# Will this change to a Trainium2 kernel pass its check?

The kernel runs 3 model parts in a row (whispd, granmoe, helium) on the 8 cores of one Trainium2 chip. It is written with Tile and Bass and kept as a source tree under src/, which a build step joins into one file. The check builds it, runs it in the instruction-level simulator with the race detector on, and compares the outputs with a reference. The source before the change passes.

## The change

~~~diff
--- a/src/schedule.py
+++ b/src/schedule.py
@@ -44,12 +44,9 @@
     cross_kv.turned(k, 0, index)
     cross_kv.lifted(k, 0)
     norms.first_gains(k)
+    qkv.seed(k)
+    biases.keys(k)
     norms.turn_in(k)
-    qkv.seed(k)
-    wait(k, k.pe, ("vec.values", 48))
-    for n in (0, 1):
-        biases.emit(k, n)
-        biases.copied(k, n)
     qkv.queries(k, index)
     qkv.keys(k, index)
     cross_kv.product_keys(k, 0, index)
@@ -60,9 +57,10 @@
     self_attn.scores(k)
     cross_kv.keys_copied(k, 0)
     self_attn.maxima(k)
-    consts.below_keys(k, 0, 6)
+    consts.below_keys(k, 0, 3)
     qkv.values(k, index)
     self_attn.rows(k)
+    biases.values(k)
     self_attn.shift(k)
     cross_kv.product_keys(k, 1, index)
     self_attn.mix(k)
@@ -84,11 +82,11 @@
         cross_kv.product_values(k, i, index)
         cross_kv.values_copied(k, i)
         if i == 2:
-            consts.below_keys(k, 6, 9)
+            consts.below_keys(k, 3, 7)
             out_proj.seed_x(k, index)
         if i == 3:
             cross_kv.piece(k, 0)
-            consts.below_keys(k, 9, 12)
+            consts.below_keys(k, 7, 12)
     norms.other_gains(k)
 def cross_attention(k, index):
     t = k.t
@@ -96,18 +94,18 @@
     cross_kv.product_values(k, 5, index)
     cross_q.seed(k)
     wait(k, k.pe, ("kv.vals", 5))
-    warm.spin(k, NORM, bank=3)
+    warm.spin(k, 6, bank=3)
     norms.before_cross(k)
     cross_kv.keys_copied(k, 5)
     cross_kv.values_copied(k, 5)
     cross_kv.piece(k, 1)
     cross_q.emit(k, index)
-    out_proj.seed_bias(k)
-    cross_attn.emit(k)
+    warm.spin(k, 8, bank=6)
+    cross_attn.emit(k, lambda: out_proj.seed_bias(k))
     cross_attn.finish(k)
     out_proj.gather(k, "heads2", t.mix_t2, t.mix_all2, ("cross.mix_t", 1))
     mlp.seed(k)
-    warm.spin(k, 18, bank=3)
+    warm.spin(k, 36, bank=3)
     granmoe_tokens.gain(k)
     fold.expert(k, 0, index)
     consts.emit_folds(k)
--- a/src/whispd/biases.py
+++ b/src/whispd/biases.py
@@ -2,19 +2,25 @@
 from src.common.matmul import row
 from src.common.order import wait
 from src.whispd.config import B_CK, B_CV, B_K, B_V, E
-def emit(k, n):
-    t, bank, ones = k.t, k.ps[(5, 6)[n]], k.t.ones
-    first_k, first_v = ((B_CK, B_CV), (B_K, B_V))[n]
-    for h in range(3):
-        at = E if h == 1 else 0
-        row(k.pe, bank[at : at + E, 192 + h : 193 + h], t.rows[0:1, first_k + h * E : first_k + h * E + E], ones[0:1, 0:1], opens=h < 2)
-    row(k.pe, bank[:, 0:192], ones[0:1, 0:128], t.rows[0:1, first_v : first_v + 192], opens=True).then_inc(k.sem("bias.pe"), 1)
-def copied(k, n):
-    t, bank = k.t, k.ps[(5, 6)[n]]
-    wait(k, k.dve, ("bias.pe", n + 1))
-    k.dve.tensor_copy(out=t.k_bias[0:E, n, 0:3:2], in_=bank[0:E, 192:195:2]).then_inc(k.sem("bias.dve"), 1)
-    k.dve.tensor_copy(out=t.k_bias[E : 2 * E, n, 1:2], in_=bank[E : 2 * E, 193:194]).then_inc(k.sem("bias.dve"), 1)
-    k.dve.tensor_copy(out=t.v_bias[:, n, :], in_=bank[:, 0:192]).then_inc(k.sem("bias.dve"), 1)
+def keys(k):
+    t, dve, bank = k.t, k.dve, k.ps[6]
+    for n, first in enumerate((B_CK, B_K)):
+        for h in range(3):
+            at, column = E if h == 1 else 0, 3 * n + h
+            last = row(k.pe, bank[at : at + E, column : column + 1], t.rows[0:1, first + h * E : first + h * E + E], t.ones[0:1, 0:1], opens=column < 2)
+    last.then_inc(k.sem("bias.pe"), 1)
+    wait(k, dve, ("bias.pe", 1))
+    by_head = bank[:, 0:6].rearrange("e (n h) -> e n h", n=2)
+    for some, heads in ((slice(0, E), slice(0, 3, 2)), (slice(E, 2 * E), slice(1, 2))):
+        dve.tensor_copy(out=t.k_bias[some, :, heads], in_=by_head[some, :, heads]).then_inc(k.sem("bias.dve"), 1)
+def values(k):
+    t, bank = k.t, k.ps[6]
+    wait(k, k.pe, ("vec.values", 48), ("bias.dve", 2))
+    for n, first in enumerate((B_CV, B_V)):
+        last = row(k.pe, bank[:, 192 * n : 192 * n + 192], t.ones[0:1, 0:128], t.rows[0:1, first : first + 192], opens=n == 0)
+    last.then_inc(k.sem("bias.pe"), 1)
+    wait(k, k.dve, ("bias.pe", 2))
+    k.dve.tensor_copy(out=t.v_bias[:].rearrange("p n v -> p (n v)"), in_=bank[:, 0:384]).then_inc(k.sem("bias.dve"), 1)
 def keys_out(k, out, bank, n, width, sem):
     t, dve = k.t, k.dve
     both = bank[0:E, 0 : 2 * width].rearrange("e (h r) -> e h r", h=2)
--- a/src/whispd/cross_attn.py
+++ b/src/whispd/cross_attn.py
@@ -1,5 +1,5 @@
 from concourse import mybir
-from src.common import exchange, softmax
+from src.common import exchange, softmax, warm
 from src.common.kinds import FREE
 from src.common.matmul import chain
 from src.common.order import wait
@@ -53,9 +53,13 @@
         last = chain(k.pe, k.ps[6][0:ROWS, h * WIDE : h * WIDE + WIDE], [(t.probs_c[:, h, i, :], values(t, i)[:, h, :])], opens=h == 0 and i == 0)
     if h == HEADS - 1:
         last.then_inc(k.sem("cross.pv"), 1)
-def emit(k):
+def emit(k, beside):
     for n in range(7):
         scores(k, n)
+        if n == 1:
+            beside()
+        if 1 < n < 6:
+            warm.spin(k, 4, bank=6)
     max_row(k, 0)
     row_copy(k, 0)
     shifted(k, 0, 0)
--- a/src/whispd/cross_kv.py
+++ b/src/whispd/cross_kv.py
@@ -24,7 +24,8 @@
     t, ps, mem_t = k.t, k.ps[5 + i % 2], k.t.mem_t[:, i % 2]
     if i == 0:
         need(k, k.pe, index, "wck.0")
-        wait(k, k.pe, ("bias.dve", 6))
+    if i == 1:
+        wait(k, k.pe, ("bias.dve", 3))
     wait(k, k.pe, ("kv.keys", max(2 * i - 2, 0)), ("kv.mem_t", i + 1))
     for n, (out, cols) in enumerate(pair_and_third(ps, 128)):
         last = chain(k.pe, out, [(t.wck[:, c, cols], mem_t[:, c, :]) for c in range(6)], opens=n == 0)
@@ -36,7 +37,7 @@
     wait(k, k.pe, ("kv.vals", max(i - 1, 0)))
     chain(k.pe, k.ps[VALUES[i]][:, 0:192], [(mem_t[:, c, :], t.wcv[:, c, :]) for c in range(6)], opens=True).then_inc(k.sem("kv.pv"), 1)
 def keys_copied(k, i):
-    wait(k, k.dve, ("kv.pk", i + 1), ("bias.dve", 3))
+    wait(k, k.dve, ("kv.pk", i + 1), ("bias.dve", 2))
     biases.keys_out(k, k.t.keys_c[0:E, i], k.ps[5 + i % 2], 0, 128, k.sem("kv.keys"))
 def values_copied(k, i):
     wait(k, k.act, ("kv.pv", i + 1))
--- a/src/whispd/qkv.py
+++ b/src/whispd/qkv.py
@@ -27,7 +27,7 @@
     k.act.copy(out=t.queries[0:E, 1, :], in_=bank[E : 2 * E, mine]).then_inc(act, 1)
 def keys(k, index):
     _products(k, index, 2, "wk", True)
-    wait(k, k.dve, ("qkv.pe", 2), ("bias.dve", 6))
+    wait(k, k.dve, ("qkv.pe", 2), ("bias.dve", 2))
     biases.keys_out(k, k.t.keys[0:E], k.ps[2], 1, 192, k.sem("qkv.dve"))
 def values(k, index):
     t, pe, bank = k.t, k.pe, k.ps[3]
--- a/src/whispd/self_attn.py
+++ b/src/whispd/self_attn.py
@@ -55,7 +55,7 @@
         for h in range(HEADS):
             last = chain(pe, ps[5][0:ROWS, h * WIDE : h * WIDE + WIDE], [(t.probs[:, j, h * 96 : h * 96 + 96], t.values[:, j, h, :])], opens=j == 0 and h == 0)
     last.then_inc(done, 1)
-    k.dve.wait_ge(done, 6)
+    wait(k, k.dve, ("self.pe", 6), ("bias.dve", 3))
     mixed = ps[5][0:ROWS, 0 : HEADS * WIDE].rearrange("q (h e) -> q h e", h=HEADS)
     softmax.divide(k.dve, t.mixed[:].rearrange("q (h e) -> q h e", h=HEADS), mixed, t.inverse[:], k.sem("self.dve"), 2, t.v_bias[0:ROWS, 1, :])
 def turned(k):
~~~

## Review

The change moves the bias products from banks 5 and 6 to bank 6 alone, splits them into keys and values, and adds warm spins on bank 6. What order does src/schedule.py give the calls around the moved ones?

~~~text
$ cat -n src/schedule.py | sed -n '1,80p'
1	from src.common import consts, exchange, stream, tables, vectors, warm
2	from src.common.order import wait
3	from src.granmoe import combine, experts, fold
4	from src.granmoe import loads as granmoe_loads
5	from src.granmoe import tokens as granmoe_tokens
6	from src.helium import attend, cache, output
7	from src.helium import loads as helium_loads
8	from src.helium import qkv as helium_qkv
9	from src.helium import tokens as helium_tokens
10	from src.whispd import biases, cross_attn, cross_kv, cross_q, handover, loads, mlp, norms, out_proj, qkv, self_attn
11	NORM = 18
12	def emit(k):
13	    early, late = granmoe_loads.weights(k)
14	    every = loads.weights(k) + early + helium_loads.caches(k) + late + helium_loads.weights(k)
15	    index = {load.name: i for i, load in enumerate(every)}
16	    enter(k, every)
17	    whispd(k, index)
18	    granmoe(k, index)
19	    helium(k, index)
20	    settle(k)
21	def enter(k, every):
22	    stream.issue(k, every, 0, 1)
23	    vectors.fetch(k, k.sp, "gain", loads.group(k, "gain"))
24	    stream.issue(k, every, 1)
25	    tables.logs(k)
26	    k.locate()
27	    vectors.fetch(k, k.pool, "keys", loads.group(k, "keys"))
28	    consts.emit(k)
29	    vectors.fetch(k, k.pool, "values", loads.group(k, "values"))
30	    exchange.meet(k)
31	    for name in ("cross", "mlp"):
32	        vectors.fetch(k, k.pool, name, loads.group(k, name))
33	    vectors.fetch(k, k.pool, "granmoe", granmoe_loads.vectors(k))
34	    vectors.fetch(k, k.pool, "helium", helium_loads.vectors(k))
35	def whispd(k, index):
36	    self_attention(k, index)
37	    cross_attention(k, index)
38	    feed_forward(k, index)
39	def self_attention(k, index):
40	    t = k.t
41	    wait(k, k.pe, ("consts.pool", 1), ("consts.dve", 2))
42	    norms.statistics(k, index)
43	    norms.normalize(k)
44	    cross_kv.turned(k, 0, index)
45	    cross_kv.lifted(k, 0)
46	    norms.first_gains(k)
47	    norms.turn_in(k)
48	    qkv.seed(k)
49	    wait(k, k.pe, ("vec.values", 48))
50	    for n in (0, 1):
51	        biases.emit(k, n)
52	        biases.copied(k, n)
53	    qkv.queries(k, index)
54	    qkv.keys(k, index)
55	    cross_kv.product_keys(k, 0, index)
56	    cross_kv.product_values(k, 0, index)
57	    cross_kv.values_copied(k, 0)
58	    cross_kv.turned(k, 1, index)
59	    cross_kv.lifted(k, 1)
60	    self_attn.scores(k)
61	    cross_kv.keys_copied(k, 0)
62	    self_attn.maxima(k)
63	    consts.below_keys(k, 0, 6)
64	    qkv.values(k, index)
65	    self_attn.rows(k)
66	    self_attn.shift(k)
67	    cross_kv.product_keys(k, 1, index)
68	    self_attn.mix(k)
69	    cross_kv.turned(k, 2, index)
70	    cross_kv.lifted(k, 2)
71	    cross_kv.product_values(k, 1, index)
72	    cross_kv.values_copied(k, 1)
73	    self_attn.turned(k)
74	    cross_kv.keys_copied(k, 1)
75	    out_proj.gather(k, "heads", t.mix_t, t.mix_all, ("self.dve", 7))
76	    source_tiles(k, index)
77	    out_proj.project(k, "heads", index, "wo", 2, t.mix_all)
78	def source_tiles(k, index):
79	    for i in range(2, 5):
80	        cross_kv.turned(k, i + 1, index)
~~~

Lines 39 to 77 show the old order: first_gains, turn_in, seed, a wait on vec.values of 48, then both bias calls before queries. What stands in the rest of src/schedule.py, where the spins and below_keys ranges change?

~~~text
$ cat -n src/schedule.py | sed -n '78,150p'
78	def source_tiles(k, index):
79	    for i in range(2, 5):
80	        cross_kv.turned(k, i + 1, index)
81	        cross_kv.lifted(k, i + 1)
82	        cross_kv.product_keys(k, i, index)
83	        cross_kv.keys_copied(k, i)
84	        cross_kv.product_values(k, i, index)
85	        cross_kv.values_copied(k, i)
86	        if i == 2:
87	            consts.below_keys(k, 6, 9)
88	            out_proj.seed_x(k, index)
89	        if i == 3:
90	            cross_kv.piece(k, 0)
91	            consts.below_keys(k, 9, 12)
92	    norms.other_gains(k)
93	def cross_attention(k, index):
94	    t = k.t
95	    cross_kv.product_keys(k, 5, index)
96	    cross_kv.product_values(k, 5, index)
97	    cross_q.seed(k)
98	    wait(k, k.pe, ("kv.vals", 5))
99	    warm.spin(k, NORM, bank=3)
100	    norms.before_cross(k)
101	    cross_kv.keys_copied(k, 5)
102	    cross_kv.values_copied(k, 5)
103	    cross_kv.piece(k, 1)
104	    cross_q.emit(k, index)
105	    out_proj.seed_bias(k)
106	    cross_attn.emit(k)
107	    cross_attn.finish(k)
108	    out_proj.gather(k, "heads2", t.mix_t2, t.mix_all2, ("cross.mix_t", 1))
109	    mlp.seed(k)
110	    warm.spin(k, 18, bank=3)
111	    granmoe_tokens.gain(k)
112	    fold.expert(k, 0, index)
113	    consts.emit_folds(k)
114	    cache.rotation(k)
115	    out_proj.project(k, "heads2", index, "wco", 6, t.mix_all2)
116	def feed_forward(k, index):
117	    warm.spin(k, NORM, bank=3)
118	    norms.before_mlp(k)
119	    tables.gelu(k)
120	    mlp.up(k, index)
121	    mlp.quarter(k)
122	    tables.logs(k)
123	    mlp.down(k, index)
124	    handover.scatter(k)
125	    fold.expert(k, 1, index)
126	    handover.emit(k)
127	def granmoe(k, index):
128	    cache.zeros(k)
129	    exchange.blank_elsewhere(k, k.t.y0_rest, k.t.y1, k.t.y2)
130	    for n in range(3):
131	        cache.keys(k, n, index)
132	    granmoe_tokens.turned(k)
133	    granmoe_tokens.factor(k)
134	    tables.silu(k)
135	    granmoe_tokens.eighth(k)
136	    experts.emit(k, index)
137	    combine.part(k)
138	def helium(k, index):
139	    tables.logs(k)
140	    warm.spin(k, 16, bank=3)
141	    combine.scatter_helium(k)
142	    combine.gather_helium(k)
143	    warm.spin(k, 16, bank=4)
144	    helium_tokens.emit(k)
145	    combine.scattered(k)
146	    helium_qkv.project(k, index)
147	    helium_qkv.rotate(k)
148	    attend.scores(k)
149	    attend.soft(k)
150	    attend.turned(k)
~~~

Which banks and semaphores does src/whispd/norms.py use?

~~~text
$ cat -n src/whispd/norms.py | sed -n '1,80p'
1	from src.common import prenorm
2	from src.common.order import wait
3	from src.common.stream import need
4	from src.whispd import config as c
5	from src.whispd.out_proj import residual
6	def _of(k, first):
7	    return k.t.gains[:, first : first + 6]
8	def _tiles(k):
9	    return [[(k.t.x[:, i, lo : lo + 384], lo, []) for lo in (0, 384)] for i in range(2)]
10	def statistics(k, index):
11	    need(k, k.dve, index, "x")
12	    prenorm.statistics(k, "ln_a", _tiles(k))
13	def normalize(k):
14	    prenorm.normalize(k, "ln_a", _tiles(k))
15	def first_gains(k):
16	    t = k.t
17	    k.dve.wait_ge(k.sem("vec.gain"), 32)
18	    k.dve.tensor_copy(out=t.gains[:, 0:12], in_=t.gains_in[:, 0:12]).then_inc(k.sem("gains.dve"), 1)
19	def turn_in(k):
20	    t = k.t
21	    k.dve.wait_ge(k.sem("gains.dve"), 1)
22	    k.act.wait_ge(k.sem("gains.dve"), 1)
23	    ready = [[("ln_a.dve", 8 + 2 * i), ("consts.pool", 1)] for i in range(2)]
24	    prenorm.transposed(k, "ln_a", 2, _of(k, c.GAIN_A), _of(k, c.BIAS_A), 2, t.h_t, ready)
25	def other_gains(k):
26	    wait(k, k.dve, ("vec.cross", 48), ("vec.mlp", 80))
27	    k.dve.tensor_copy(out=k.t.gains[:, 12:36], in_=k.t.gains_in[:, 12:36]).then_inc(k.sem("gains.dve"), 1)
28	    k.dve.wait_ge(k.sem("gains.dve"), 2)
29	    k.act.wait_ge(k.sem("gains.dve"), 2)
30	def before_cross(k):
31	    prenorm.residual(k, "ln_c", residual(k, "heads"), _of(k, c.GAIN_C), _of(k, c.BIAS_C), 2, k.t.h_t[:, :, 0:96])
32	def before_mlp(k):
33	    prenorm.residual(k, "ln_m", residual(k, "heads2"), _of(k, c.GAIN_M), _of(k, c.BIAS_M), 2, k.t.h_t[:, :, 0:96])
~~~

Which banks do turned, lifted and product_keys in src/whispd/cross_kv.py write, and which waits guard them?

~~~text
$ cat -n src/whispd/cross_kv.py | sed -n '1,70p'
1	from src.common import exchange
2	from src.common.matmul import chain
3	from src.common.order import wait
4	from src.common.stream import need
5	from src.common.transpose import turn
6	from src.whispd import biases
7	from src.whispd.config import E, HEADS, WIDE
8	from src.whispd.qkv import pair_and_third
9	OWN = 6
10	PIECES = ((0, 4), (4, 6))
11	VALUES = (3, 2, 3, 2, 3, 7)
12	def values(t, i):
13	    return t.values_c[:, i, 0 : HEADS * WIDE].rearrange("p (h e) -> p h e", h=HEADS)
14	def turned(k, i, index):
15	    t = k.t
16	    need(k, k.pe, index, f"mem.{(0, 1, 1, 3, 3, 3)[i]}")
17	    wait(k, k.pe, ("kv.mem_t", i))
18	    turn(k.pe, [(k.pb[7][:, c * 128 : c * 128 + 128], t.mem[:, i, c:768:6]) for c in range(6)], t.ident).then_inc(k.sem("kv.turned"), 1)
19	def lifted(k, i):
20	    t = k.t
21	    wait(k, k.act, ("kv.turned", i + 1), ("kv.pv", max(i - 1, 0)))
22	    k.act.copy(out=t.mem_t[:, i % 2], in_=k.pb[7][:, 0:768].rearrange("p (c r) -> p c r", c=6)).then_inc(k.sem("kv.mem_t"), 1)
23	def product_keys(k, i, index):
24	    t, ps, mem_t = k.t, k.ps[5 + i % 2], k.t.mem_t[:, i % 2]
25	    if i == 0:
26	        need(k, k.pe, index, "wck.0")
27	        wait(k, k.pe, ("bias.dve", 6))
28	    wait(k, k.pe, ("kv.keys", max(2 * i - 2, 0)), ("kv.mem_t", i + 1))
29	    for n, (out, cols) in enumerate(pair_and_third(ps, 128)):
30	        last = chain(k.pe, out, [(t.wck[:, c, cols], mem_t[:, c, :]) for c in range(6)], opens=n == 0)
31	    last.then_inc(k.sem("kv.pk"), 1)
32	def product_values(k, i, index):
33	    t, mem_t = k.t, k.t.mem_t[:, i % 2]
34	    if i == 0:
35	        need(k, k.pe, index, "wcv.0")
36	    wait(k, k.pe, ("kv.vals", max(i - 1, 0)))
37	    chain(k.pe, k.ps[VALUES[i]][:, 0:192], [(mem_t[:, c, :], t.wcv[:, c, :]) for c in range(6)], opens=True).then_inc(k.sem("kv.pv"), 1)
38	def keys_copied(k, i):
39	    wait(k, k.dve, ("kv.pk", i + 1), ("bias.dve", 3))
40	    biases.keys_out(k, k.t.keys_c[0:E, i], k.ps[5 + i % 2], 0, 128, k.sem("kv.keys"))
41	def values_copied(k, i):
42	    wait(k, k.act, ("kv.pv", i + 1))
43	    by_head = k.ps[VALUES[i]][:, 0:192].rearrange("r (h e) -> r h e", h=HEADS)
44	    k.act.copy(out=values(k.t, i)[:, :, 0:E], in_=by_head).then_inc(k.sem("kv.vals"), 1)
45	def piece(k, n):
46	    t, (lo, hi) = k.t, PIECES[n]
47	    wait(k, k.pool, ("kv.keys", 2 * hi), ("kv.vals", hi))
48	    flat = lambda ap: ap.rearrange("p i h e -> p (i h e)")
49	    exchange.across_halves(k, f"kv.in{n}", [
50	        (flat(t.keys_c[0:E, OWN + lo : OWN + hi]), flat(t.keys_c[0:E, lo:hi])),
51	        tuple(t.values_c[:, a + lo : a + hi].rearrange("p i w -> p (i w)") for a in (OWN, 0)),
52	    ])
~~~

Which banks and tiles does src/whispd/cross_attn.py use?

~~~text
$ cat -n src/whispd/cross_attn.py | sed -n '1,80p'
1	from concourse import mybir
2	from src.common import exchange, softmax
3	from src.common.kinds import FREE
4	from src.common.matmul import chain
5	from src.common.order import wait
6	from src.common.transpose import turn
7	from src.whispd.config import E, HEADS, ROWS, SCALE, TILES, WIDE
8	from src.whispd.cross_kv import values
9	ROUNDS = 3
10	ORDER = ((0, 0), (0, 1), (1, 0), (1, 1), (0, 2), (1, 2), (2, 0), (2, 1), (2, 2))
11	RING = 2
12	SHIFTED = (5, 7)
13	def scores(k, n):
14	    t, (h, j) = k.t, ORDER[n]
15	    bank = k.ps[2 + n % RING]
16	    if n < ORDER.index((0, j)) + 1:
17	        wait(k, k.pe, *(((("cq.act", 2), ("kv.keys", 8), ("consts.below", 12)), (("kv.keys", 12),), ())[j]))
18	        if j:
19	            exchange.landed(k, k.pe, f"kv.in{j - 1}", 2 * exchange.EACH)
20	    if n >= RING:
21	        wait(k, k.pe, ("cross.max", n - RING + 1))
22	    chain(k.pe, bank[0:ROWS, :].rearrange("q (i r) -> q i r", i=4), [(t.queries_c[:, h, :], t.keys_c[:, 4 * j : 4 * j + 4, h, :])], opens=True).then_inc(k.sem("cross.s"), 1)
23	    k.dve.wait_ge(k.sem("cross.s"), n + 1)
24	    at = ROUNDS * h + j
25	    softmax.negated_max(k.dve, t.neg9[:, at : at + 1], bank[0:ROWS, :]).then_inc(k.sem("cross.max"), 1)
26	    if j == ROUNDS - 1:
27	        k.dve.wait_ge(k.sem("cross.max"), n + 1)
28	        k.dve.tensor_reduce(out=t.neg[:, h : h + 1], in_=t.neg9[:, 3 * h : 3 * h + 3], axis=FREE, op=mybir.AluOpType.min).then_inc(k.sem("cross.min"), 1)
29	def max_row(k, h):
30	    t = k.t
31	    wait(k, k.pe, ("cross.min", h + 1), ("cross.row", h))
32	    src = k.ps[4][E : E + 1, h * 96 : h * 96 + 96]
33	    softmax.max_row(k.pe, src, t.neg[:, h : h + 1], t.ident).then_inc(k.sem("cross.r"), 1)
34	def row_copy(k, h):
35	    k.act.wait_ge(k.sem("cross.r"), h + 1)
36	    k.act.copy(out=k.t.queries_c[E : E + 1, h, :], in_=k.ps[4][E : E + 1, h * 96 : h * 96 + 96]).then_inc(k.sem("cross.row"), 1)
37	def shifted(k, h, j):
38	    t, u = k.t, ROUNDS * h + j
39	    bank = k.ps[SHIFTED[u % 2]]
40	    wait(k, k.pe, ("cross.exp", u - 1) if u >= 2 else ("kv.vals", 6))
41	    wait(k, k.pe, ("cross.row", h + 1))
42	    for i in range(4):
43	        last = k.pe.matmul(bank[:, i * 96 : i * 96 + 96], lhsT=t.keys_c[:, 4 * j + i, h, :], rhs=t.queries_c[:, h, :], start=i == 0, stop=True, skip_group_check=True)
44	    last.then_inc(k.sem("cross.st"), 1)
45	    k.act.wait_ge(k.sem("cross.st"), u + 1)
46	    out = t.probs_c[:, h, 4 * j : 4 * j + 4, :]
47	    softmax.weights(k.act, out, bank[:, 0:384].rearrange("r (i q) -> r i q", i=4), SCALE).then_inc(k.sem("cross.exp"), 1)
48	def mix(k, h):
49	    t = k.t
50	    for i in range(TILES):
51	        if i % 4 == 0:
52	            wait(k, k.pe, ("cross.exp", ROUNDS * h + i // 4 + 1))
53	        last = chain(k.pe, k.ps[6][0:ROWS, h * WIDE : h * WIDE + WIDE], [(t.probs_c[:, h, i, :], values(t, i)[:, h, :])], opens=h == 0 and i == 0)
54	    if h == HEADS - 1:
55	        last.then_inc(k.sem("cross.pv"), 1)
56	def emit(k):
57	    for n in range(7):
58	        scores(k, n)
59	    max_row(k, 0)
60	    row_copy(k, 0)
61	    shifted(k, 0, 0)
62	    scores(k, 7)
63	    max_row(k, 1)
64	    row_copy(k, 1)
65	    shifted(k, 0, 1)
66	    scores(k, 8)
67	    shifted(k, 0, 2)
68	    shifted(k, 1, 0)
69	    mix(k, 0)
70	    shifted(k, 1, 1)
71	    shifted(k, 1, 2)
72	    max_row(k, 2)
73	    row_copy(k, 2)
74	    mix(k, 1)
75	    for j in range(ROUNDS):
76	        shifted(k, 2, j)
77	    mix(k, 2)
78	def finish(k):
79	    t = k.t
80	    wait(k, k.dve, ("cross.pv", 1))
~~~

Hazards named: DVE reads bank 6 in keys_copied for tile 5 against spin(8, bank=6); turn_in against the key biases in bank 6; the start flags of columns 2 to 5. Does src/whispd/cross_q.py hold a PE wait on keys_copied?

~~~text
$ cat -n src/whispd/cross_q.py | sed -n '1,60p'
1	from src.common.matmul import chain, row
2	from src.common.order import wait
3	from src.common.prenorm import ORDER, ready
4	from src.common.stream import need
5	from src.whispd.config import B_CQ, E
6	from src.whispd.qkv import pair_and_third
7	def seed(k):
8	    wait(k, k.pe, ("vec.cross", 48), ("self.dve", 7))
9	    for i, (out, cols) in enumerate(pair_and_third(k.ps[4], 96)):
10	        row(k.pe, out, k.t.rows[0:1, B_CQ + cols.start : B_CQ + cols.stop], k.t.ones[0:1, 0:96], opens=i == 0)
11	def emit(k, index):
12	    t, ps = k.t, k.ps[4]
13	    need(k, k.pe, index, "wcq.0")
14	    for out, cols in pair_and_third(ps, 96):
15	        for c in ORDER:
16	            if cols.start == 0:
17	                ready(k, k.pe, "ln_c", c)
18	            last = chain(k.pe, out, [(t.wcq[:, c, cols], t.h_t[:, c, 0:96])])
19	    last.then_inc(k.sem("cq.pe"), 1)
20	    k.act.wait_ge(k.sem("cq.pe"), 1)
21	    k.act.copy(out=t.queries_c[0:E, 0:3:2, :], in_=ps[0:E, 0:192].rearrange("e (h q) -> e h q", h=2)).then_inc(k.sem("cq.act"), 1)
22	    k.act.copy(out=t.queries_c[0:E, 1, :], in_=ps[E : 2 * E, 0:96]).then_inc(k.sem("cq.act"), 1)
~~~

cross_q.emit waits for ln_c.lo and ln_c.hi and wcq, and names no kv.keys, while keys_copied(5) follows before_cross on the DVE. Which banks does src/common/prenorm.py write and read, and what does the PE wait for?

~~~text
$ cat -n src/common/prenorm.py | sed -n '1,80p'
1	from src.common.kinds import ADD, FN, MUL, SUB
2	from src.common.order import wait
3	from src.common.transpose import turn
4	EPS = 1e-5
5	def statistics(k, name, tiles):
6	    t, d = k.t, k.sem(name + ".dve")
7	    for i, tile in enumerate(tiles):
8	        for j, (src, _, waits) in enumerate(tile):
9	            wait(k, k.dve, *waits)
10	            k.dve.bn_stats(out=t.ln_stats[:, i, j, :], in_=src).then_inc(d, 1)
11	        k.dve.wait_ge(d, 3 * i + 2)
12	        k.dve.bn_aggr(out=t.ln_mean[:, i, :], in_=t.ln_stats[:, i].rearrange("p a b -> p (a b)")).then_inc(d, 1)
13	        rstd(k, name, i)
14	def rstd(k, name, i):
15	    t, a = k.t, k.sem(name + ".act")
16	    wait(k, k.act, (name + ".dve", 3 * i + 3))
17	    k.act.activation(out=t.ln_rstd[:, i : i + 1], in_=t.ln_mean[:, i, 1:2], func=FN.Ln, bias=EPS).then_inc(a, 1)
18	    k.act.wait_ge(a, 2 * i + 1)
19	    k.act.activation(out=t.ln_rstd[:, i : i + 1], in_=t.ln_rstd[:, i : i + 1], func=FN.Exp, scale=-0.5).then_inc(a, 1)
20	def normalize(k, name, tiles):
21	    t, d = k.t, k.sem(name + ".dve")
22	    for i, tile in enumerate(tiles):
23	        k.dve.wait_ge(k.sem(name + ".act"), 2 * i + 2)
24	        for src, first, _ in tile:
25	            xn = t.xn[:, i, first : first + src.shape[-1]]
26	            k.dve.tensor_scalar(out=xn, in0=src, scalar1=t.ln_mean[:, i, 0:1], scalar2=t.ln_rstd[:, i : i + 1], op0=SUB, op1=MUL).then_inc(d, 1)
27	def normalize_banks(k, name, tile):
28	    t, d = k.t, k.sem(name + ".dve")
29	    (one, _, _), (two, first, _) = tile
30	    k.dve.wait_ge(k.sem(name + ".act"), 2)
31	    k.dve.scalar_tensor_tensor(out=t.ln_shift[:], in0=t.ln_mean[:, 0, 0:1], scalar=-1.0, in1=t.ln_rstd[:, 0:1], op0=MUL, op1=MUL).then_inc(d, 1)
32	    k.dve.tensor_scalar(out=t.xn[:, 0, 0:first], in0=one, scalar1=t.ln_mean[:, 0, 0:1], scalar2=t.ln_rstd[:, 0:1], op0=SUB, op1=MUL).then_inc(d, 1)
33	    wait(k, k.act, (name + ".dve", 4))
34	    k.act.activation(out=t.xn[:, 0, first:768], in_=two, func=FN.Identity, scale=t.ln_rstd[:, 0:1], bias=t.ln_shift[:, 0:1]).then_inc(k.sem(name + ".act"), 1)
35	def transposed(k, name, m, gain, bias, bank, out, ready_at):
36	    t, rows = k.t, 96 * m
37	    for i in range(m):
38	        wait(k, k.pe, *ready_at[i])
39	        for part in (0, 1):
40	            dst = k.pb[bank + part]
41	            last = turn(k.pe, [(dst[:, c * rows + i * 96 : c * rows + i * 96 + 96], t.xn[:, i, 3 * part + c : 768 : 6]) for c in range(3)], t.ident)
42	            if i == m - 1:
43	                last.then_inc(k.sem(name + ".pe"), 1)
44	    k.dve.wait_ge(k.sem(name + ".pe"), 1)
45	    for c in range(3):
46	        src = k.pb[bank][:, c * rows : (c + 1) * rows]
47	        k.dve.tensor_scalar(out=out[:, c, :], in0=src, scalar1=gain[:, c : c + 1], scalar2=bias[:, c : c + 1], op0=MUL, op1=ADD).then_inc(k.sem(name + ".lo"), 1)
48	    k.act.wait_ge(k.sem(name + ".pe"), 2)
49	    for c in range(3, 6):
50	        src = k.pb[bank + 1][:, (c - 3) * rows : (c - 2) * rows]
51	        k.act.activation(out=out[:, c, :], in_=src, func=FN.Identity, scale=gain[:, c : c + 1], bias=bias[:, c : c + 1]).then_inc(k.sem(name + ".hi"), 1)
52	def residual(k, name, tile, gain, bias, bank, out):
53	    statistics(k, name, [tile])
54	    normalize_banks(k, name, tile)
55	    transposed(k, name, 1, gain, bias, bank, out, [[(name + ".dve", 5), (name + ".act", 3)]])
56	ORDER = (0, 3, 1, 4, 2, 5)
57	def ready(k, engine, name, c):
58	    engine.wait_ge(k.sem(name + (".lo" if c < 3 else ".hi")), c % 3 + 1)
~~~

What instructions does src/common/warm.py emit, over which columns of the bank, and with which waits?

~~~text
$ cat -n src/common/warm.py | sed -n '1,40p'
1	def spin(k, count, bank=7):
2	    for _ in range(count):
3	        k.pe.matmul(k.ps[bank][:, 0:128], lhsT=k.t.ident[:], rhs=k.t.ident[:], start=True, stop=True, skip_group_check=True)
~~~

keys_copied calls biases.keys_out for bank 5 + i % 2. Which engine and which columns of the bank does keys_out read, and how is kv.keys counted?

~~~text
$ cat -n src/whispd/biases.py | sed -n '1,40p'
1	from src.common.kinds import ADD
2	from src.common.matmul import row
3	from src.common.order import wait
4	from src.whispd.config import B_CK, B_CV, B_K, B_V, E
5	def emit(k, n):
6	    t, bank, ones = k.t, k.ps[(5, 6)[n]], k.t.ones
7	    first_k, first_v = ((B_CK, B_CV), (B_K, B_V))[n]
8	    for h in range(3):
9	        at = E if h == 1 else 0
10	        row(k.pe, bank[at : at + E, 192 + h : 193 + h], t.rows[0:1, first_k + h * E : first_k + h * E + E], ones[0:1, 0:1], opens=h < 2)
11	    row(k.pe, bank[:, 0:192], ones[0:1, 0:128], t.rows[0:1, first_v : first_v + 192], opens=True).then_inc(k.sem("bias.pe"), 1)
12	def copied(k, n):
13	    t, bank = k.t, k.ps[(5, 6)[n]]
14	    wait(k, k.dve, ("bias.pe", n + 1))
15	    k.dve.tensor_copy(out=t.k_bias[0:E, n, 0:3:2], in_=bank[0:E, 192:195:2]).then_inc(k.sem("bias.dve"), 1)
16	    k.dve.tensor_copy(out=t.k_bias[E : 2 * E, n, 1:2], in_=bank[E : 2 * E, 193:194]).then_inc(k.sem("bias.dve"), 1)
17	    k.dve.tensor_copy(out=t.v_bias[:, n, :], in_=bank[:, 0:192]).then_inc(k.sem("bias.dve"), 1)
18	def keys_out(k, out, bank, n, width, sem):
19	    t, dve = k.t, k.dve
20	    both = bank[0:E, 0 : 2 * width].rearrange("e (h r) -> e h r", h=2)
21	    wide = t.k_bias[0:E, n, 0:3:2].rearrange("e (h o) -> e h o", o=1).broadcast_to([E, 2, width])
22	    dve.tensor_tensor(out=out[:, 0:3:2, :], in0=both, in1=wide, op=ADD).then_inc(sem, 1)
23	    dve.tensor_scalar(out=out[:, 1, :], in0=bank[E : 2 * E, 0:width], scalar1=t.k_bias[E : 2 * E, n, 1:2], scalar2=None, op0=ADD).then_inc(sem, 1)
~~~

PE waits for kv.keys 12 in scores at line 17 of src/whispd/cross_attn.py, after the new spin(8, bank=6). Can need for wcq.0 in src/common/stream.py order the PE after keys_copied(5)?

~~~text
$ cat -n src/common/stream.py | sed -n '1,60p'
1	RING, TRICKLE = 8, 3
2	class Load:
3	    def __init__(self, name, dst, src, after=(), trickle=False):
4	        self.name, self.dst, self.src, self.after, self.trickle = name, dst, src, after, trickle
5	def slot(k, i):
6	    return k.sem(f"stream.{i % RING}")
7	def complete(k, engine, i):
8	    engine.wait_ge(slot(k, i), 16 * (i // RING + 1))
9	def issue(k, loads, first=0, end=None):
10	    for i, load in list(enumerate(loads))[first:end]:
11	        for name, count in load.after:
12	            k.sp.wait_ge(k.sem(name), count)
13	        ahead = i - (TRICKLE if load.trickle else RING)
14	        if ahead >= 0:
15	            complete(k, k.sp, ahead)
16	        if load.trickle and i >= RING:
17	            complete(k, k.sp, i - RING)
18	        k.sp.dma_start(out=load.dst, in_=load.src).then_inc(slot(k, i), 16)
19	def need(k, engine, index, name):
20	    complete(k, engine, index[name])
~~~

Are the instructions of src/ in a critical section or under the Tile scheduler, by the lines of src/ that name it?

~~~text
$ grep -rnE 'tile_critical|psum|def banks|TileContext|alloc|tc\.' src
src/main.py:14:    nc = tc.nc
src/main.py:16:    with slab, banks as psum:
src/main.py:17:        k = Context(tc, ins, psum, shared.PLACES + whispd_plan.PLACES + granmoe_plan.PLACES + helium_plan.PLACES)
src/main.py:18:        with tc.tile_critical(name="stack", no_gpsimd_drain=True):
src/common/arena.py:23:        tensor = nc.alloc_sbuf_tensor_at(name, list(shape), dtype, offset=FIRST + REGIONS[region][0] + at)
src/common/arena.py:26:def banks(psum):
src/common/arena.py:27:    wide = psum[:, :].bitcast(BF16)
src/common/arena.py:28:    f32 = [psum[:, 512 * b : 512 * (b + 1)] for b in range(8)]
src/common/arena.py:34:        nc.psum_tensor("banks", [128, 8 * 512], F32),
src/common/context.py:4:    def __init__(self, tc, ins, psum, placings):
src/common/context.py:5:        nc = self.nc = tc.nc
src/common/context.py:9:        self.ps, self.pb = arena.banks(psum)
src/common/context.py:13:            self._sems[name] = self.tc.alloc_semaphore(name, fresh=True)
~~~

stream.need only waits for load counts, and src/main.py line 18 opens a critical section, so likely no Tile wait is added to these banks. Nothing read orders spin(8, bank=6) after keys_copied(5). Does the check report this pair as a race?

## Verdict

1. The change moves the bias products to bank 6, splits them, and adds spins in bank 6.
2. Bank 6 reuse: turn_in uses banks 2 and 3; biases.values waits for bias.dve 2; product_keys(1) waits for bias.dve 3. Closed.
3. The spins inside cross_attn.emit come after scores(1), which waits for kv.keys 12. Closed.
4. The heaviest risk is spin(8, bank=6) after cross_q.emit. product_keys(5) fills bank 5 + 1 = 6, and keys_copied(5) reads it on the DVE after before_cross.
5. Before the change, the next PE write of bank 6 was mix, behind the kv.keys 12 wait (cross_attn.py line 17). Now the PE writes columns 0 to 127 having waited for kv.vals 5, ln_c.lo, ln_c.hi and wcq.0.
6. The ln_c.lo increments precede keys_copied(5) on the DVE, ln_c.hi comes from ACT, and wcq.0 is a load count. None orders the spins after the two DVE reads, so the pair is a data race.
7. Left open: the start flags of columns 2 to 5, weighed as likely harmless.

Forecast: data race.

## The check

~~~text
tile_stack_whispd_granmoe_helium.py: 46 modules, 1616 lines
E   concourse.bass_interp.WorkerRaceCondition: Worker process crashed during simulation: 1 (exit code 1), 2 (exit code 1), 3 (exit code 1), 4 (exit code 1), 8 (exit code 1)
E   Worker 1 raised bass_rust.PsumBankConflict: PSUM bank conflict (core 0): PE WRITE(banks) and the earlier DVE READ(banks) both use PSUM bank 6, partitions 0-31, and nothing orders them: the earlier instruction is DVE instruction #62 and engine PE is only synchronized with DVE instructions through #61. Two engines may not access one 2048-byte PSUM bank within the same 32-partition quadrant at the same time, reads included and whether or not their bytes overlap (here partitions 0-63 on DVE and 0-127 on PE): the bank is one single-ported RAM per partition and the hardware does not arbitrate. On trn2 the NEFF runs to completion and NRT reports TRAINIUM_NC_ERROR_TYPE_PSUM_COLLISION (NRT_EXEC_COMPLETED_WITH_ERR, code 1004), a colliding read can return corrupted data and a colliding Activation or DVE write is mostly dropped; measured for every pairing of a PE write, an Activation read or write and a DVE read or write in one block, clean across quadrants and across banks. Order the two with a semaphore wait, or put them on different banks. (neuron-cc's scheduler fences such pairs, in a pa
E   Prior Instruction I-5037 : DVE TensorTensor wait:S[bias.dve]>=2 out=[dt.bfloat16@timed_kernel/keys_c_138_set+1920:[[4608, 64], [256, 2], [1, 128]]] in=[dt.float32@banks_set+3072:[[4096, 64], [1, 256]], dt.float32@timed_kernel/k_bias_118_set:[[6, 64], [2, 2], [0, 128]]] op=AluOpType.add  update:S[kv.keys]++1 layer=timed_kernel
E   Current Instruction I-6603 :  PE Matmult out=[dt.float32@banks_set+3072:[[4096, 128], [1, 128]]] in=[dt.bfloat16@timed_kernel/ident_94_set:[[128, 128], [1, 128]], dt.bfloat16@timed_kernel/ident_94_set:[[128, 128], [1, 128]]] start_tensor_calc=True stop_tensor_calc=True tile_size=(128, 128) tile_position=(0, 0)  layer=timed_kernel
E   Prior READ AP: PhysicalAccessPattern(ap=[[4096, 64], [1, 256]], offset=3072, dtype=dt.float32, dynamic_ap_info=None, memref='banks', memsetref='banks_set', shape_register=None, bass_ap=None)
E   Current WRITE AP: PhysicalAccessPattern(ap=[[4096, 128], [1, 128]], offset=3072, dtype=dt.float32, dynamic_ap_info=None, memref='banks', memsetref='banks_set', shape_register=None, bass_ap=None)
E   Prior Instruction Traceback:
E     File "test_sim_stack_whispd_granmoe_helium.py", line 1161, in test_tile_stack_whispd_granmoe_helium
E       _rtest()
E     File "test_sim_stack_whispd_granmoe_helium.py", line 867, in test_tile_stack_whispd_granmoe_helium
E       _ret = tile_stack_whispd_granmoe_helium_kernel(tc, ins, outs)
E     File "src/main.py:19, in tile_stack_whispd_granmoe_helium_kernel
E       schedule__emit(k)
E     File "src/schedule.py:17, in schedule__emit
E       schedule__whispd(k, index)
E     File "src/schedule.py:37, in schedule__whispd
E       schedule__cross_attention(k, index)
E     File "src/schedule.py:99, in schedule__cross_attention
E       whispd_cross_kv__keys_copied(k, 5)
E     File "src/whispd/cross_kv.py:41, in whispd_cross_kv__keys_copied
E       whispd_biases__keys_out(k, k.t.keys_c[0:whispd_config__E, i], k.ps[5 + i % 2], 0, 128, k.sem("kv.keys"))
E     File "src/whispd/biases.py:28, in whispd_biases__keys_out
E       dve.tensor_tensor(out=out[:, 0:3:2, :], in0=both, in1=wide, op=common_kinds__ADD).then_inc(sem, 1)
E   Current Instruction Traceback:
E     File "test_sim_stack_whispd_granmoe_helium.py", line 1161, in test_tile_stack_whispd_granmoe_helium
E       _rtest()
E     File "test_sim_stack_whispd_granmoe_helium.py", line 867, in test_tile_stack_whispd_granmoe_helium
E       _ret = tile_stack_whispd_granmoe_helium_kernel(tc, ins, outs)
E     File "src/main.py:19, in tile_stack_whispd_granmoe_helium_kernel
E       schedule__emit(k)
E     File "src/schedule.py:17, in schedule__emit
E       schedule__whispd(k, index)
E     File "src/schedule.py:37, in schedule__whispd
E       schedule__cross_attention(k, index)
E     File "src/schedule.py:103, in schedule__cross_attention
E       common_warm__spin(k, 8, bank=6)
E     File "src/common/warm.py:3, in common_warm__spin
E       k.pe.matmul(k.ps[bank][:, 0:128], lhsT=k.t.ident[:], rhs=k.t.ident[:], start=True, stop=True, skip_group_check=True)
E   (The other workers' errors are in this exception's `raised`, and on stderr.)
1 failed
~~~

## Finding the cause

The check did report the pair: PE spin against the DVE read of bank 6, through lines 99 and 103 of the changed src/schedule.py. Bank 3 was last read by values_copied(4) and by the ln_c.hi copies. Does moving the eight spins to bank 3 clear the check?

The message names a PSUM bank conflict on bank 6: DVE TensorTensor from cross_kv.keys_copied(k, 5), schedule.py line 99, against the PE matmul of warm.spin(k, 8, bank=6), line 103. product_keys(5) writes bank 5 + 5 % 2 = 6, and the DVE reads it after before_cross. PE reaches the spins having waited for ln_c.lo 3, ln_c.hi 3, kv.vals 5 and the wcq load; the DVE increments of ln_c.lo precede the read, so DVE is known through instruction 61 while the read is 62. The kv.keys 12 wait stands later, in scores(1). The added line warm.spin(k, 8, bank=6) set it off.

~~~diff
--- a/src/schedule.py
+++ b/src/schedule.py
@@ -100,7 +100,7 @@
     cross_kv.values_copied(k, 5)
     cross_kv.piece(k, 1)
     cross_q.emit(k, index)
-    warm.spin(k, 8, bank=6)
+    warm.spin(k, 8, bank=3)
     cross_attn.emit(k, lambda: out_proj.seed_bias(k))
     cross_attn.finish(k)
     out_proj.gather(k, "heads2", t.mix_t2, t.mix_all2, ("cross.mix_t", 1))
~~~

The check likely passes. Bank 3 was read by values_copied(4), covered by kv.vals 5, and by the ACT copies of ln_c, covered by ln_c.hi 3; its next writer is scores(1) on the PE. The spins inside cross_attn.emit stay in bank 6, behind kv.keys 12.

~~~text
tile_stack_whispd_granmoe_helium.py: 46 modules, 1616 lines
Relative error of output 0 in the simulator: 4.685e-03
Relative error of output 1 in the simulator: 5.063e-03
Relative error of output 2 in the simulator: 6.050e-03
1 passed
~~~

## Why

In src/schedule.py the change added warm.spin(k, 8, bank=6) after cross_q.emit. The DVE reads PSUM bank 6 in cross_kv.keys_copied(k, 5), which follows norms.before_cross, and the PE waits for kv.keys 12 only later, in scores(1) of src/whispd/cross_attn.py. The waits on ln_c.lo count DVE increments that precede that read. The run stopped with PsumBankConflict between this read, DVE instruction 62, and the spin's matmul, with the PE synchronized with the DVE through 61. With only these eight spins moved to bank 3, the check passed, while the spins inside cross_attn.emit stayed in bank 6.

In these versions, the other PE writes that follow product_keys(5) in bank 6 held behind the kv.keys 12 wait, as mix did before the change, and the eight spins placed ahead of it conflicted with the DVE read.

Read before the verdict: src/schedule.py:1-80, src/schedule.py:78-150, src/whispd/norms.py:1-80, src/whispd/cross_kv.py:1-70, src/whispd/cross_attn.py:1-80, src/whispd/cross_q.py:1-60, src/common/prenorm.py:1-80, src/common/warm.py:1-40, src/whispd/biases.py:1-40, src/common/stream.py:1-60.
